# Will this change to a Trainium2 kernel pass its check?

The kernel runs 3 model parts in a row (loftr, citri, dsdec) on the 8 cores of one Trainium2 chip. It is written with Tile and Bass and kept as a source tree under src/, which a build step joins into one file. The check builds it, runs it in the instruction-level simulator with the race detector on, and compares the outputs with a reference. The source before the change passes.

## The change

~~~diff
--- a/src/citri/down.py
+++ b/src/citri/down.py
@@ -25,7 +25,6 @@
         if o == 0:
             stream.wait(nc.tensor, k, WDOWN)
             nc.tensor.wait_ge(k.small.bdown, 16)
-            nc.tensor.wait_ge(k.act, act)
             for i in range(8):
                 nc.tensor.matmul(out[i], a.brow[:, i // 4, i % 4 * 128:i % 4 * 128 + 128], a.pat[:], start=i == 0, stop=False, skip_group_check=True)
         elif o > 1:
--- a/src/citri/norm.py
+++ b/src/citri/norm.py
@@ -7,21 +7,19 @@
         engine.wait_ge(k.pe, pe - 2 + i)
         for src, b, c, m in conv.parts(a, i):
             copy(a.ub[:, b, c], src).then_inc(sem, 1)
-    n = u = n._replace(act=n.act + 4, dve=n.dve + 2)
-    n = fill(0, n)
-    nc.tensor.wait_ge(k.act, u.act)
-    nc.tensor.wait_ge(k.dve, u.dve)
-    n = norms.mean(k, n, a.ones10[:], 2, 128, [a.ub[:, b, :] for b in range(8)], a.mu2[:])
-    n = fill(1, n)
+    n = n._replace(act=n.act + 4, dve=n.dve + 2)
+    nc.tensor.wait_ge(k.act, n.act)
+    nc.tensor.wait_ge(k.dve, n.dve)
+    n = m = norms.mean(k, n, a.ones10[:], 2, 128, [a.ub[:, b, :] for b in range(8)], a.mu2[:])
+    n = fill(1, fill(0, n))
     spans = (slice(0, 3), slice(3, 6), slice(6, 8))
-    n = norms.center(k, n, [(src, a.c2[:, b, c], a.mu2[:, c], m) for i in range(3) for src, b, c, m in conv.parts(a, i)],
-                     [(a.c2[:, s, :], a.c2q[:, s, :], 2 * i + 2) for i, s in enumerate(spans)])
-    squares = n.act
+    n = c = norms.center(k, n, m.act, [(src, a.c2[:, b, cols], a.mu2[:, cols], count) for i in range(3) for src, b, cols, count in conv.parts(a, i)],
+                         [(a.c2[:, s, :], a.c2q[:, s, :], 2 * i + 2) for i, s in enumerate(spans)])
+    n = w = norms.weigh(k, n, a.c2, a.vc2, [(VEC["g_a"] + b, c.act - 2 + s // 3) for s, b in enumerate(ORDER)])
     n = fill(2, n)
-    n = norms.deviation(k, n, a.ones10[:], 3, 128, [(a.c2q[:, b, :], squares - 2 + b // 3) for b in range(8)], a.eps[:, 1:2], a.rs3[:])
-    act = n.act
+    n = d = norms.deviation(k, n, a.ones10[:], 3, 128, [(a.c2q[:, b, :], c.act - 2 + b // 3) for b in range(8)], a.eps[:, 1:2], a.rs3[:])
     n = fill(3, n)
-    return norms.scale(k, n, act, a.c2, a.rs3[:], a.h3, 128, a.vc2, [VEC["g_a"] + b for b in ORDER])
+    return norms.scale(k, n, d.act, w.dve, a.c2, a.rs3[:], a.h3, 128)
 def bias(k, n):
     k.nc.vector.wait_ge(k.act, n.act)
     bias = k.a.vc2[:, VEC["b_a"]:VEC["b_a"] + 8].rearrange("p (h q) -> p q h", h=2)
--- a/src/citri/up.py
+++ b/src/citri/up.py
@@ -13,7 +13,7 @@
         out = a.f32(o % 4)
         if o >= 4 or not own:
             nc.tensor.wait_ge(k.act, n.act + o - 3 if o >= 4 else free[o])
-        ready = [[(k.dve, dve - 7 + i), stream.landed(k, WUP + b // 4)] if own and o == 0 else [] for i, b in enumerate(ORDER)]
+        ready = [[(k.dve, dve - 1 + i // 4), stream.landed(k, WUP + b // 4)] if own and o == 0 else [] for i, b in enumerate(ORDER)]
         product(k, out[:, 0:width], ((block(a.wup, b, o), x[:, i, 0:width], *ready[i]) for i, b in enumerate(ORDER))).then_inc(k.pe, 1)
         if own:
             at = VEC["b_up"] + o
--- a/src/common/norms.py
+++ b/src/common/norms.py
@@ -7,15 +7,20 @@
     nc.scalar.wait_ge(k.pe, n.pe + 1)
     nc.scalar.copy(mu, out).then_inc(k.act, 1)
     return n._replace(pe=n.pe + 1, act=n.act + 1)
-def center(k, n, parts, squares):
+def center(k, n, act, parts, squares):
     nc = k.nc
-    nc.vector.wait_ge(k.act, n.act)
+    nc.vector.wait_ge(k.act, act)
     for src, out, mu, m in parts:
         nc.vector.tensor_tensor(out, src, spread(mu, 1, m), OP.subtract).then_inc(k.dve, 1)
     for src, out, after in squares:
         nc.scalar.wait_ge(k.dve, n.dve + after)
         nc.scalar.activation(out=out, in_=src, func=AF.Square).then_inc(k.act, 1)
     return n._replace(act=n.act + len(squares), dve=n.dve + len(parts))
+def weigh(k, n, c, vectors, blocks):
+    for b, (g, act) in enumerate(blocks):
+        k.nc.vector.wait_ge(k.act, act)
+        k.nc.vector.tensor_scalar(c[:, b, :], c[:, b, :], vectors[:, g:g + 1], None, OP.mult).then_inc(k.dve, 1)
+    return n._replace(dve=n.dve + len(blocks))
 def deviation(k, n, ones, bank, width, squares, eps, rstd):
     nc = k.nc
     out = k.a.f32(bank)[:, 0:width]
@@ -25,10 +30,11 @@
     nc.scalar.wait_ge(k.act, n.act + 1)
     nc.scalar.activation(out=rstd, in_=rstd, func=AF.Exp, scale=-0.5).then_inc(k.act, 1)
     return n._replace(pe=n.pe + 1, act=n.act + 2)
-def scale(k, n, act, c, rstd, out, width, vectors, gains):
-    nc = k.nc
-    nc.vector.wait_ge(k.act, act)
-    for b, g in enumerate(gains):
-        nc.vector.scalar_tensor_tensor(out[:, b, 0:width], c[:, b, :], vectors[:, g:g + 1], rstd, OP.mult, OP.mult).then_inc(k.dve, 1)
-    return n._replace(dve=n.dve + len(gains))
+def scale(k, n, act, dve, c, rstd, out, width):
+    m = c.shape[1] // 2
+    k.nc.vector.wait_ge(k.dve, dve)
+    k.nc.vector.wait_ge(k.act, act)
+    for s in (slice(0, m), slice(m, 2 * m)):
+        k.nc.vector.tensor_tensor(out[:, s, 0:width], c[:, s, :], spread(rstd, 1, m), OP.mult).then_inc(k.dve, 1)
+    return n._replace(dve=n.dve + 2)
 
--- a/src/dsdec/cache.py
+++ b/src/dsdec/cache.py
@@ -10,25 +10,26 @@
     k.nc.vector.tensor_copy(k.a.wukT[:].rearrange("p h c -> p (h c)"), k.a.bf(bank)).then_inc(k.dve, 1)
     return n._replace(dve=n.dve + 1)
 def turned(k, n, first, banks):
-    for i, (*pair, act, dve) in enumerate(banks):
+    for i, (*pair, one, two) in enumerate(banks):
         for h in range(2):
-            k.nc.tensor.wait_ge(*((k.dve, dve) if h else (k.act, act)))
+            k.nc.tensor.wait_ge(*(one, two)[h])
             if h == 0:
                 stream.wait(k.nc.tensor, k, LAT[first + i])
             cols = [slice(128 * (2 * h + c), 128 * (2 * h + c) + 128) for c in range(2)]
             transposes.turn(k, pair[h], ((k.a.lat[first + i][:, j, cols[c]], c * 512 + j * 128) for c in range(2) for j in range(4))).then_inc(k.pe, 1)
     return n._replace(pe=n.pe + 2 * len(banks))
-def copied(k, n, first, banks, pe, alone=False):
+def copied(k, n, first, banks, pe, alone=False, halves=(0, 1)):
     nc = k.nc
     act, dve = (nc.scalar, nc.scalar.copy, k.act), (nc.vector, nc.vector.tensor_copy, k.dve)
     for i, (*pair, _, _) in enumerate(banks):
-        for h, (engine, copy, sem) in enumerate((dve if alone else act, dve)):
+        for h in halves:
+            engine, copy, sem = (dve if alone else act, dve)[h]
             engine.wait_ge(k.pe, pe + 2 * i + h + 1)
             copy(k.a.latT[first + i][:, 2 * h:2 * h + 2, :].rearrange("p c s -> p (c s)"), k.a.bf(pair[h])).then_inc(sem, 1)
     m = len(banks)
-    return n._replace(act=n.act + (0 if alone else m), dve=n.dve + (2 * m if alone else m))
+    return n._replace(act=n.act + (0 if alone else m), dve=n.dve + (len(halves) * m if alone else m))
 def latents(k, n, first, banks):
-    banks = [(x, y, n.act + left, n.dve + left) for x, y, left in banks]
+    banks = [(x, y, (k.act, n.act + left), (k.dve, n.dve + left)) for x, y, left in banks]
     return copied(k, turned(k, n, first, banks), first, banks, n.pe)
 def rotary(k, n, banks):
     nc, a = k.nc, k.a
--- a/src/loftr/mlp.py
+++ b/src/loftr/mlp.py
@@ -14,14 +14,15 @@
     consts.warm(k, 1, 6)
     nc.tensor.wait_ge(k.act, n.act)
     nc.tensor.wait_ge(k.dve, n.dve)
-    n = norms.mean(k, n, a.ones5[:], 7, NP, [a.x1b[:, b, :] for b in range(4)], a.mu1[:])
+    n = m = norms.mean(k, n, a.ones5[:], 7, NP, [a.x1b[:, b, :] for b in range(4)], a.mu1[:])
     n = wait(n)
-    n = norms.center(k, n, [(half[h], a.c1[:, 2 * h:2 * h + 2, :], a.mu1[:], 2) for h in range(2)],
-                     [(a.c1[:, 2 * h:2 * h + 2, :], a.c1q[:, 2 * h:2 * h + 2, :], h + 1) for h in range(2)])
+    n = c = norms.center(k, n, m.act, [(half[h], a.c1[:, 2 * h:2 * h + 2, :], a.mu1[:], 2) for h in range(2)],
+                         [(a.c1[:, 2 * h:2 * h + 2, :], a.c1q[:, 2 * h:2 * h + 2, :], h + 1) for h in range(2)])
+    n = w = norms.weigh(k, n, a.c1, a.vc1, [(VEC["g_m"] + b, c.act - 1 + b // 2) for b in range(4)])
     n = filled(n)
-    n = norms.deviation(k, n, a.ones5[:], 0, NP, [(a.c1q[:, b, :], n.act - 1 + b // 2) for b in range(4)], a.eps[:, 0:1], a.rs2[:])
-    n = more(n)
-    return norms.scale(k, n, n.act, a.c1, a.rs2[:], a.h2, NP, a.vc1, [VEC["g_m"] + b for b in range(4)])
+    n = d = norms.deviation(k, n, a.ones5[:], 0, NP, [(a.c1q[:, b, :], c.act - 1 + b // 2) for b in range(4)], a.eps[:, 0:1], a.rs2[:])
+    n = more(n, m.act)
+    return norms.scale(k, n, d.act, w.dve, a.c1, a.rs2[:], a.h2, NP)
 def bias(k, n):
     k.nc.vector.wait_ge(k.act, n.act)
     k.nc.vector.tensor_copy(k.a.h2[:, :, NP:NP + 1], k.a.vc1[:, VEC["b_m"]:VEC["b_m"] + 4].unsqueeze(2)).then_inc(k.dve, 1)
@@ -33,7 +34,7 @@
         out = a.f32(1 + o % 4)
         if o >= 4:
             nc.tensor.wait_ge(k.act, n.act + o - 3)
-        product(k, out[:, 0:NP + 1], ((block(a.wmup, i, o), a.h2[:, i, :], *[(k.dve, n.dve - 3 + i)] * (o == 0)) for i in range(4))).then_inc(k.pe, 1)
+        product(k, out[:, 0:NP + 1], ((block(a.wmup, i, o), a.h2[:, i, :], *[(k.dve, n.dve - 1 + i // 2)] * (o == 0)) for i in range(4))).then_inc(k.pe, 1)
         at = VEC["b_mup"] + o
         nc.vector.wait_ge(k.pe, n.pe + o + 1)
         nc.vector.tensor_tensor(a.gb1[:, o:o + 1], out[:, NP:NP + 1], a.vc1[:, at:at + 1], OP.add).then_inc(k.dve, 1)
--- a/src/schedule.py
+++ b/src/schedule.py
@@ -75,10 +75,10 @@
         n = o = oproj.run(k, n, m.dve)
         n = mlp.bias(k, n)
         late = []
-        def more(n):
-            late.extend((n.pe, ((0, 7, n.act - 1, 0),)))
+        def more(n, act):
+            late.extend((n.pe, ((7, 0, (k.act, act), (k.act, n.act - 1)),)))
             return cache.turned(k, n, 1, late[1])
-        n = mlp.norm(k, n, *between(k, 0, (3, 4, 0, 0)), more)
+        n = mlp.norm(k, n, *between(k, 0, (3, 4, (k.act, 0), (k.act, 0))), more)
         n = mlp.up(k, n)
         n = cache.copied(k, n, 1, late[1], late[0], alone=True)
         vectors.vectors(k)
@@ -93,7 +93,7 @@
         c = n.pe
         n = norm2.bias(k, vectors.blank(k, n))
         k.nc.gpsimd.nop().then_inc(k.mark.begun, 1)
-        pe, one, two = [], ((4, 6, n.act + 5, 0),), []
+        pe, one, two = [], ((6, 4, (k.act, 0), (k.act, n.act + 6)),), []
         def fill(i, n):
             pe.append(n.pe)
             if i == 0:
@@ -101,8 +101,8 @@
             if i == 1:
                 return cache.turned(k, n, 2, one)
             if i == 2:
-                n = cache.copied(k, n, 2, one, pe[1], alone=True)
-                two.append((7, 4, 0, n.dve))
+                n = cache.copied(k, n, 2, one, pe[1], alone=True, halves=(0,))
+                two.append((7, 6, (k.act, 0), (k.dve, n.dve)))
                 return n
             k.nc.scalar.wait_ge(k.act, n.act)
             k.nc.scalar.nop().then_inc(k.mark.norm3, 1)
@@ -111,16 +111,16 @@
         n = norm2.run(k, n, c, fill)
         k.nc.vector.wait_ge(k.dve, n.dve)
         k.nc.vector.nop().then_inc(k.mark.h3, 1)
+        h3 = n.dve
+        n = cache.copied(k, n, 2, one, pe[1], alone=True, halves=(1,))
         k.nc.scalar.wait_ge(k.act, n.act)
         k.nc.scalar.nop().then_inc(k.mark.y0r, 1)
         close(k, n, "dense")
     k.tc.no_sync_barrier()
-    return n, pe[3], two
-def half(k, n, pe, two):
+    return n, h3, pe[3], two
+def half(k, n, dve, pe, two):
     with section(k, "pair", "01237", plan2.PAIR, ("gate", 3, "e2s psend", "45")):
         n = vectors.pad(k, n, k.a.wgate)
-        dve = n.dve
-        n = cache.copied(k, n, 3, two, pe)
         n = up.run(k, n, True, dve)
         n = vectors.gains(k, n, k.a.wq3, 0, 384, *(stream.landed(k, plan3.WQ + i) for i in range(stream.PIECES)))
         before = n.act
@@ -128,7 +128,7 @@
         stream.run(k, plan2.WSQ, [load2.squeeze(k), load3.keys(k), load2.excite(k)])
         load3.latent(k)
         n = up.run(k, n, False, free=[before - 3 + b for b in range(4)], between=down.rows(k, n, before))
-        n = n._replace(pe=n.pe + 1)
+        n = cache.copied(k, n._replace(pe=n.pe + 1), 3, two, pe)
         n = gate.sums(k, n, k.mark.gate)
         m, act = n, n.act
         n = down.partial(k, n, range(1), act)
~~~

## Review

No result precedes this one. The change reorders norm work, splits gains into norms.weigh, and moves lat transposes and copies between banks. This look asks how src/schedule.py orders the sections around the edited lines, which banks each section holds, and what runs between the moved copies.

~~~text
$ cat -n src/schedule.py | sed -n '1,80p'
1	from src.citri import conv, down, gate, pair, up
2	from src.citri import load as load2
3	from src.citri import norm as norm2
4	from src.citri import out as out2
5	from src.citri import plan as plan2
6	from src.common import consts, rows, stream
7	from src.common.kernel import START
8	from src.common.sections import close, section, solo
9	from src.dsdec import cache, context, final, latent, scores, vectors, weights
10	from src.dsdec import down as down3
11	from src.dsdec import load as load3
12	from src.dsdec import mlp as mlp3
13	from src.dsdec import oproj as oproj3
14	from src.dsdec import plan as plan3
15	from src.dsdec import query as query3
16	from src.loftr import kv, load, mlp, norm, oproj, out, query, state
17	from src.loftr import plan as plan1
18	def first(k):
19	    with section(k, "state", "01234567", plan1.STATE, ("state", 4, "ssend"), ("taps", 1, "vc2")):
20	        load.start(k)
21	        n = consts.fixed(k, START)
22	        n = kv.counts(k, state.blank(k, n))
23	        k.nc.tensor.wait_ge(k.dve, 1)
24	        consts.warm(k, 3, 38)
25	        n = g = norm.gains(k, n)
26	        consts.warm(k, 3, 8)
27	        n = s = norm.stats(k, n, 0)
28	        n = r = norm.rows(k, n, 0, s.act)
29	        consts.warm(k, 3, 24)
30	        n, ready = norm.blocks(k, n, 0, r.pe, g.act)
31	        n = load2.taps(k, n, k.mark.taps)
32	        n = s = norm.stats(k, n, 1)
33	        n = p = kv.first(k, n, 0, ready)
34	        n = u = norm.rows(k, n, 1, s.act)
35	        n = m = kv.low(k, n, 0, p.pe)
36	        n, ready = norm.blocks(k, n, 1, u.pe, g.act)
37	        n = e = kv.power(k, n, 0, m.dve)
38	        k.nc.tensor.wait_ge(k.pool, 3)
39	        n = p = kv.second(k, n, 0, ready)
40	        n = m = kv.low(k, n, 1, p.pe)
41	        n = kv.keys(k, n, 0, e.act)
42	        n = p = kv.first(k, n, 1)
43	        n = e = kv.power(k, n, 1, m.dve)
44	        n = kv.values(k, n, 0, p.pe)
45	        n = p = kv.second(k, n, 1)
46	        f = n
47	        n = kv.keys(k, n, 1, e.act)
48	        n = kv.values(k, n, 1, p.pe)
49	        consts.warm(k, 5, 4)
50	        kv.state(k, f, 0, k.mark.state)
51	        n = kv.state(k, n, 1, k.mark.state)
52	        n = query.project(k, n)
53	        n = consts.means(k, n)
54	        close(k, n, "state")
55	    return n
56	def between(k, b, bank):
57	    before = []
58	    def wait(n):
59	        before.append(n.pe)
60	        return cache.turned(k, n, b, (bank,))
61	    return wait, lambda n: cache.copied(k, n, b, (bank,), before[0], alone=True)
62	def second(k, n):
63	    a = k.a
64	    with section(k, "dense", "4567", plan1.DENSE + plan2.DENSE, ("begun", 1, "h3 y0r"), ("norm3", 1, "wup", "0123")):
65	        k.nc.sync.wait_ge(k.dve, n.dve - 3)
66	        up, rest = load.weights(k, "w_mup", "w_mdown")
67	        stream.run(k, plan1.WO, [*load.weights(k, "w_o"), load3.cache(k, 0), *stream.pieces(up), load3.cache(k, 1), *stream.pieces(rest)])
68	        n = conv.diagonals(k, n, range(8))
69	        n = down.begin(k, n)
70	        n = state.total(k, n)
71	        n = query.mix(k, n)
72	        m = n
73	        n = oproj.begin(k, n)
74	        n = load.columns(k, n)
75	        n = o = oproj.run(k, n, m.dve)
76	        n = mlp.bias(k, n)
77	        late = []
78	        def more(n):
79	            late.extend((n.pe, ((0, 7, n.act - 1, 0),)))
80	            return cache.turned(k, n, 1, late[1])
~~~

Lines 62 to 80 show section dense on banks 4567, with the norm3 mark over banks 0123. The rest of the order was not shown. This look asks what runs from the mlp to the pair section, and what follows half.

~~~text
$ cat -n src/schedule.py | sed -n '80,159p'
80	            return cache.turned(k, n, 1, late[1])
81	        n = mlp.norm(k, n, *between(k, 0, (3, 4, 0, 0)), more)
82	        n = mlp.up(k, n)
83	        n = cache.copied(k, n, 1, late[1], late[0], alone=True)
84	        vectors.vectors(k)
85	        n = vectors.turn(k, n)
86	        n = mlp.down(k, n)
87	        stream.run(k, plan2.WUP, [*load2.up(k), *(load3.cache(k, b) for b in range(2, 4))])
88	        stream.run(k, plan2.WDOWN, [load2.down(k, o.pe), *load3.queries(k)])
89	        down.bias(k)
90	        n, ready = conv.edges(k, n)
91	        n = load2.columns(k, vectors.columns(k, n, 2), 3)
92	        n = conv.run(k, n, ready)
93	        c = n.pe
94	        n = norm2.bias(k, vectors.blank(k, n))
95	        k.nc.gpsimd.nop().then_inc(k.mark.begun, 1)
96	        pe, one, two = [], ((4, 6, n.act + 5, 0),), []
97	        def fill(i, n):
98	            pe.append(n.pe)
99	            if i == 0:
100	                return out.copy(k, out.turn(k, n), n.pe + 2, (0,))
101	            if i == 1:
102	                return cache.turned(k, n, 2, one)
103	            if i == 2:
104	                n = cache.copied(k, n, 2, one, pe[1], alone=True)
105	                two.append((7, 4, 0, n.dve))
106	                return n
107	            k.nc.scalar.wait_ge(k.act, n.act)
108	            k.nc.scalar.nop().then_inc(k.mark.norm3, 1)
109	            k.nc.scalar.preload_act_table_set("gelu_apprx_tanh_and_others")
110	            return out.copy(k, cache.turned(k, n, 3, two), pe[0] + 2, (1, 2))
111	        n = norm2.run(k, n, c, fill)
112	        k.nc.vector.wait_ge(k.dve, n.dve)
113	        k.nc.vector.nop().then_inc(k.mark.h3, 1)
114	        k.nc.scalar.wait_ge(k.act, n.act)
115	        k.nc.scalar.nop().then_inc(k.mark.y0r, 1)
116	        close(k, n, "dense")
117	    k.tc.no_sync_barrier()
118	    return n, pe[3], two
119	def half(k, n, pe, two):
120	    with section(k, "pair", "01237", plan2.PAIR, ("gate", 3, "e2s psend", "45")):
121	        n = vectors.pad(k, n, k.a.wgate)
122	        dve = n.dve
123	        n = cache.copied(k, n, 3, two, pe)
124	        n = up.run(k, n, True, dve)
125	        n = vectors.gains(k, n, k.a.wq3, 0, 384, *(stream.landed(k, plan3.WQ + i) for i in range(stream.PIECES)))
126	        before = n.act
127	        stream.behind(k, 1)
128	        stream.run(k, plan2.WSQ, [load2.squeeze(k), load3.keys(k), load2.excite(k)])
129	        load3.latent(k)
130	        n = up.run(k, n, False, free=[before - 3 + b for b in range(4)], between=down.rows(k, n, before))
131	        n = n._replace(pe=n.pe + 1)
132	        n = gate.sums(k, n, k.mark.gate)
133	        m, act = n, n.act
134	        n = down.partial(k, n, range(1), act)
135	        n = gate.squeeze(k, n, k.mark.gate)
136	        n = vectors.gains(k, n, k.a.wkv, 0, 72, (k.small.latent, 16))
137	        n = down.partial(k, n, range(1, 8), act)
138	        close(k, n, "pair")
139	    return n
140	def third(k, n):
141	    a = k.a
142	    with section(k, "gate", "01234567", plan3.GATE, ("kvs", 1, "kvs"), ("qs", 2, "qs y1r")):
143	        stream.behind(k, 2)
144	        stream.run(k, plan3.LAT[4], load3.third(k))
145	        t = cache.turn_keys(k, n, 5)
146	        n = gate.excite(k, t, lambda n: cache.copy_keys(k, n, 5, t.pe))
147	        n = w = down.own(k, n, range(4))
148	        n = gate.forward(k, n)
149	        n = q = query3.project(k, n)
150	        n = query3.absorb(k, n, q, k.mark.qs, k.mark.kvs)
151	        n = down.gated(k, n, 0, w.pe)
152	        n = w = down.own(k, n, range(4, 8))
153	        k.nc.tensor.wait_ge(k.mark.qs, 2)
154	        k.nc.tensor.wait_ge(k.mark.kvs, 1)
155	        n = cache.rotary(k, n, (1, 2, 3))
156	        n = g = down.gated(k, n, 1, w.pe)
157	        n = cache.latents(k, n, 4, ((4, 0, 0), (5, 1, 0)))
158	        n = out2.turn(k, n, g.dve, k.mark.y1r)
159	        close(k, n, "gate")
~~~

Lines 96 to 137 answer the order: two is turned at line 110, and its copy moves from line 123 to after line 130, with banks 7 and 6 in place of 7 and 4. The function below half, third, opens the gate section. This look asks how down.py uses banks, act and the k.act wait that the change drops.

~~~text
$ cat -n src/citri/down.py | sed -n '1,70p'
1	from src.citri.config import NEXT, SUM, VEC
2	from src.citri.pair import HALF
3	from src.citri.plan import WDOWN
4	from src.common import stream
5	from src.common.gemm import block, product
6	from src.common.ops import AF, OP
7	W, BANK = 14, 5
8	def begin(k, n):
9	    a = k.a
10	    k.nc.gpsimd.memset(a.pat[:, 0:6], 1.0).then_inc(k.pool, 1)
11	    k.nc.gpsimd.memset(a.pat[:, 6:7], 128.0).then_inc(k.pool, 1)
12	    k.nc.gpsimd.memset(a.pat[:, 7:14], 0.0).then_inc(k.pool, 1)
13	    return n._replace(pool=n.pool + 3)
14	def bias(k):
15	    k.nc.sync.dma_start(out=k.a.brow[0:1, 0:2, :].rearrange("o i c -> o (i c)"), in_=k.ins["citri_b_down0"].rearrange("(o c) -> o c", o=1)).then_inc(k.small.bdown, 16)
16	def rows(k, n, act):
17	    nc, a = k.nc, k.a
18	    out = [a.f32(BANK)[:, o * W:o * W + W] for o in range(8)]
19	    def piece(i):
20	        nc.tensor.wait_ge(k.act, act + i + 1)
21	        for o in range(8):
22	            ins = nc.tensor.matmul(out[o], block(a.wdown, i, o), a.hid2[:, i, :, NEXT.start:SUM + 1:2], start=False, stop=i == 7, skip_group_check=True)
23	        return ins
24	    def between(o):
25	        if o == 0:
26	            stream.wait(nc.tensor, k, WDOWN)
27	            nc.tensor.wait_ge(k.small.bdown, 16)
28	            nc.tensor.wait_ge(k.act, act)
29	            for i in range(8):
30	                nc.tensor.matmul(out[i], a.brow[:, i // 4, i % 4 * 128:i % 4 * 128 + 128], a.pat[:], start=i == 0, stop=False, skip_group_check=True)
31	        elif o > 1:
32	            piece(o - 2)
33	        if o == 7:
34	            piece(6)
35	            piece(7).then_inc(k.pe, 1)
36	    return between
37	def partial(k, n, blocks, act):
38	    nc, a = k.nc, k.a
39	    for i, o in enumerate(blocks):
40	        out = a.f32(o % 4)[:, 0:128]
41	        if o >= 4:
42	            nc.tensor.wait_ge(k.act, act + o - 3)
43	        product(k, out, ((block(a.wdown, i, o), a.hid2[:, i, 1, 0:128]) for i in range(8))).then_inc(k.pe, 1)
44	        at = VEC["b_down"] + o
45	        bias = a.vc2[:, at:at + 1]
46	        (nc.scalar if o < 5 else nc.vector).wait_ge(k.pe, n.pe + i + 1)
47	        if o < 5:
48	            nc.scalar.activation(out=a.psend[:, o, :], in_=out, func=AF.Identity, bias=bias).then_inc(k.act, 1)
49	        else:
50	            nc.vector.tensor_scalar(a.psend[:, o, :], out, bias, None, OP.add).then_inc(k.dve, 1)
51	    late = sum(o >= 5 for o in blocks)
52	    return n._replace(pe=n.pe + len(blocks), act=n.act + len(blocks) - late, dve=n.dve + late)
53	def own(k, n, blocks):
54	    for o in blocks:
55	        out = k.a.f32(6 + o // 4)
56	        product(k, out[:, o % 4 * 128:o % 4 * 128 + 128], ((block(k.a.wdown, i, o), k.a.hid2[:, i, 0, 0:128]) for i in range(8)), start=o % 4 == 0, stop=False, shared=True)
57	        if o % 4 == 3:
58	            k.nc.tensor.wait_ge(k.pair.parts, HALF)
59	            k.nc.tensor.matmul(out[:], k.a.ident[:], k.a.precv[:, o - 3:o + 1, :], start=False, stop=True, skip_group_check=True).then_inc(k.pe, 1)
60	            n = n._replace(pe=n.pe + 1)
61	    return n
62	def gated(k, n, h, pe):
63	    a = k.a
64	    k.nc.vector.wait_ge(k.pe, pe)
65	    for o in range(4 * h, 4 * h + 4):
66	        src = a.f32(6 + h)[:, o % 4 * 128:o % 4 * 128 + 128]
67	        k.nc.vector.scalar_tensor_tensor(a.y1T[:, o, :], src, a.gl[:, 2, o:o + 1], a.y0o[:, o % 4, :], OP.mult, OP.add).then_inc(k.dve, 1)
68	    return n._replace(dve=n.dve + 4)
~~~

The lines answer that rows writes bank 5 (lines 7, 18, 22, 30), that line 28 is the wait dropped, and that own starts banks 6 and 7 (line 55). This look asks how section, close and solo place banks and order sections.

~~~text
$ cat -n src/common/sections.py | sed -n '1,80p'
1	CLOSERS = 4
2	def section(k, name, banks, names, *ready):
3	    done = {(getattr(k.fin, name), CLOSERS): k.a.pick(names, banks)} | {(getattr(k.mark, m), value): k.a.pick(*what) for m, value, *what in ready}
4	    return k.tc.tile_critical(name=name, done=done)
5	def solo(k, mark, *tensors):
6	    return k.tc.tile_critical(name=mark, done={(getattr(k.mark, mark), 1): list(tensors)})
7	def close(k, n, name):
8	    for engine, sem, count in ((k.nc.tensor, k.pe, n.pe), (k.nc.scalar, k.act, n.act), (k.nc.vector, k.dve, n.dve), (k.nc.gpsimd, k.pool, n.pool)):
9	        engine.wait_ge(sem, count)
10	        engine.nop().then_inc(getattr(k.fin, name), 1)
~~~

Lines 2 to 10 of sections.py answer it: done ties tiles and banks to a mark count or to fin at 4. The pair section lists 01237 and 45 but not bank 6, which the moved copy reads. Which lines in src use PSUM banks, brow, the sections' banks, or call second and half?

~~~text
$ grep -rnE 'brow|\.bf\(|f32\(|def pick|section\(|solo\(|half\(|second\(k, n\)|tile_critical' src
src/citri/down.py:15:    k.nc.sync.dma_start(out=k.a.brow[0:1, 0:2, :].rearrange("o i c -> o (i c)"), in_=k.ins["citri_b_down0"].rearrange("(o c) -> o c", o=1)).then_inc(k.small.bdown, 16)
src/citri/down.py:18:    out = [a.f32(BANK)[:, o * W:o * W + W] for o in range(8)]
src/citri/down.py:30:                nc.tensor.matmul(out[i], a.brow[:, i // 4, i % 4 * 128:i % 4 * 128 + 128], a.pat[:], start=i == 0, stop=False, skip_group_check=True)
src/citri/down.py:40:        out = a.f32(o % 4)[:, 0:128]
src/citri/down.py:55:        out = k.a.f32(6 + o // 4)
src/citri/down.py:66:        src = a.f32(6 + h)[:, o % 4 * 128:o % 4 * 128 + 128]
src/citri/gate.py:10:    y = a.f32(BANK)[:, 0:8 * W].rearrange("p (b j c) -> p b j c", b=8, j=2)
src/citri/gate.py:22:    out = a.f32(4)[:, 0:1]
src/citri/gate.py:42:        ins = nc.tensor.matmul(a.f32(4)[:, o:o + 1], a.wex[:, o * 128:o * 128 + 128], a.sqb[:], start=True, stop=True)
src/citri/gate.py:45:    nc.vector.tensor_tensor(a.gl[:, 1, :], a.f32(4)[:, 0:8], a.vc2[:, VEC["b_ex"]:VEC["b_ex"] + 8], OP.add).then_inc(k.dve, 1)
src/citri/plan.py:6:    "brow pat y0o gb2 h3 h3p hid2 vc2 wup wdown wsq wuk ysb wgate latT3 vc3 wq3 wkv wex "
src/citri/conv.py:29:        out = a.f32(BANKS[s // 3])[:, (s % 3) * CONV_N:(s % 3 + 1) * CONV_N]
src/citri/conv.py:37:    bank = a.f32(BANKS[i])[:, 0:m * CONV_N].rearrange("p (b c) -> p b c", b=m)
src/citri/up.py:13:        out = a.f32(o % 4)
src/citri/load.py:17:    k.nc.scalar.copy(k.a.vc2[:, 0:88], k.a.bf(7)[:, 0:88]).then_inc(mark, 1)
src/citri/out.py:5:        ins = nc.tensor.transpose(a.bf(6)[:, b * 128:b * 128 + 128], a.y1T[:, b, :], a.ident[:])
src/citri/out.py:8:    nc.scalar.copy(a.y1r[:], a.bf(6)).then_inc(mark, 1)
src/citri/pair.py:5:    with solo(k, "pair", k.a.h3[:], k.a.h3p[:], *tensors):
src/citri/pair.py:10:    with solo(k, "parts", k.a.psend[:], k.a.precv[:]):
src/schedule.py:19:    with section(k, "state", "01234567", plan1.STATE, ("state", 4, "ssend"), ("taps", 1, "vc2")):
src/schedule.py:62:def second(k, n):
src/schedule.py:64:    with section(k, "dense", "4567", plan1.DENSE + plan2.DENSE, ("begun", 1, "h3 y0r"), ("norm3", 1, "wup", "0123")):
src/schedule.py:119:def half(k, n, pe, two):
src/schedule.py:120:    with section(k, "pair", "01237", plan2.PAIR, ("gate", 3, "e2s psend", "45")):
src/schedule.py:142:    with section(k, "gate", "01234567", plan3.GATE, ("kvs", 1, "kvs"), ("qs", 2, "qs y1r")):
src/schedule.py:162:    with section(k, "attend", "01234567", plan3.ATTEND, ("mixs", 1, "mixs")):
src/schedule.py:203:    n, *two = second(k, n)
src/schedule.py:206:    n = half(k, n, *two)
src/schedule.py:211:    with solo(k, "y0", k.y0[:, :], a.y0r[:]):
src/schedule.py:216:    with solo(k, "rows1", k.y1[:, :], a.y1r[:]):
src/schedule.py:222:    with section(k, "project", "34", plan3.PROJECT, ("os", 1, "os")):
src/schedule.py:228:    with section(k, "mlp", "2356", plan3.MLP, ("hid3", 1, "hid3")):
src/schedule.py:236:    with solo(k, "y1", k.y1[:, :], a.y1r[:]):
src/schedule.py:240:    with section(k, "final", "01234", plan3.FINAL, *((f"out{q}", 1, f"y2r{q}") for q in range(4))):
src/common/arena.py:15:    ("e0", [128, 184], BF), ("edge", [128, 4], F32), ("eps", [128, 4], F32), ("brow", [128, 4, 512], BF),
src/common/arena.py:99:    def pick(self, names, banks=""):
src/common/arena.py:101:    def f32(self, i):
src/common/sections.py:2:def section(k, name, banks, names, *ready):
src/common/sections.py:4:    return k.tc.tile_critical(name=name, done=done)
src/common/sections.py:5:def solo(k, mark, *tensors):
(111 lines in all)
~~~

Line 203 unpacks h3 into two and line 206 passes it on, so the arguments match; arena.py line 15 places brow, and line 99 defines pick. The list of 111 lines is cut, so writers of brow rows remain open. How does the library treat a tile that a tile_critical touches but done omits?

~~~text
$ grep -rnE 'def tile_critical|done_|_done|critical.*(done|tile)|not.*in done|\bdone\b' lib/concourse
(library or docs, not printed)
~~~

The grep pointed to lib/concourse/tile_rust.pyi, lines 849 to 854, for the declaration of tile_critical with its done argument, and did not show how unlisted tiles behave. What do these lines say about accesses that done leaves out, such as bank 6 in section pair?

~~~text
$ cat -n lib/concourse/tile_rust.pyi | sed -n '846,922p'
(library or docs, not printed)
~~~

Those lines show the signature alone and did not show what happens to unlisted tiles. Bank 6 in the pair section stays open. What do the pages in docs/ say of done= in a tile_critical, of tiles it leaves out, and of who waits?

~~~text
$ grep -rnE 'done=|`done`' docs
(library or docs, not printed)
~~~

The grep pointed to docs/trainium-docs/programming-models/02-tile.md, lines 118 to 160. Line 160 says that a section with done= keeps its drains, with a warning, where the dict omits a tensor written in the context or one placed with alloc_sbuf_tensor_at, and also where a sem_clear or a dma_reset stands in the body. What do these lines rule for the bank 6 read in pair, which done omits?

~~~text
$ cat -n docs/trainium-docs/programming-models/02-tile.md | sed -n '116,166p'
(library or docs, not printed)
~~~

For a section with done=, line 153 answers that Tile holds back a body instruction until prior work on each tensor it uses is finished; line 160 answers that omitting a context-written tensor is one of the cases that keep the drains, with a warning. Hazards open: stale callers of norms and cache, banks 4, 5 and 6, the read of bank 6 against own, brow. Who calls these functions, and who writes banks?

~~~text
$ grep -rnE 'norms\.(center|scale|deviation)|cache\.(turned|copied|latents)|^BANKS|BANKS? = |brow|bf\([45b]|k\.bank|psum|self\.banks|\.pick|for b in banks|"(WUP|PAIR|DENSE)|^(PAIR|DENSE)|def spread|"c2"|"c1"|k\.mark\.gate|halves' src
src/citri/down.py:7:W, BANK = 14, 5
src/citri/down.py:15:    k.nc.sync.dma_start(out=k.a.brow[0:1, 0:2, :].rearrange("o i c -> o (i c)"), in_=k.ins["citri_b_down0"].rearrange("(o c) -> o c", o=1)).then_inc(k.small.bdown, 16)
src/citri/down.py:30:                nc.tensor.matmul(out[i], a.brow[:, i // 4, i % 4 * 128:i % 4 * 128 + 128], a.pat[:], start=i == 0, stop=False, skip_group_check=True)
src/citri/norm.py:17:    n = norms.center(k, n, [(src, a.c2[:, b, c], a.mu2[:, c], m) for i in range(3) for src, b, c, m in conv.parts(a, i)],
src/citri/norm.py:21:    n = norms.deviation(k, n, a.ones10[:], 3, 128, [(a.c2q[:, b, :], squares - 2 + b // 3) for b in range(8)], a.eps[:, 1:2], a.rs3[:])
src/citri/norm.py:24:    return norms.scale(k, n, act, a.c2, a.rs3[:], a.h3, 128, a.vc2, [VEC["g_a"] + b for b in ORDER])
src/citri/plan.py:2:DENSE = (
src/citri/plan.py:5:PAIR = (
src/citri/plan.py:6:    "brow pat y0o gb2 h3 h3p hid2 vc2 wup wdown wsq wuk ysb wgate latT3 vc3 wq3 wkv wex "
src/citri/conv.py:4:BANKS = (0, 1, 7)
src/main.py:5:    halves = {"citri_w_up0": (None, "hbm"), "citri_b_up0": ("hbm",), "citri_w_down0": ("hbm", None)}
src/main.py:7:    return halves | columns | {"dsdec_w_uk": (None, CORES, None), "dsdec_lat_past": (CORES, None, None), "dsdec_rot_past": (CORES, None, None)}
src/schedule.py:60:        return cache.turned(k, n, b, (bank,))
src/schedule.py:61:    return wait, lambda n: cache.copied(k, n, b, (bank,), before[0], alone=True)
src/schedule.py:80:            return cache.turned(k, n, 1, late[1])
src/schedule.py:83:        n = cache.copied(k, n, 1, late[1], late[0], alone=True)
src/schedule.py:102:                return cache.turned(k, n, 2, one)
src/schedule.py:104:                n = cache.copied(k, n, 2, one, pe[1], alone=True)
src/schedule.py:110:            return out.copy(k, cache.turned(k, n, 3, two), pe[0] + 2, (1, 2))
src/schedule.py:123:        n = cache.copied(k, n, 3, two, pe)
src/schedule.py:132:        n = gate.sums(k, n, k.mark.gate)
src/schedule.py:135:        n = gate.squeeze(k, n, k.mark.gate)
src/schedule.py:157:        n = cache.latents(k, n, 4, ((4, 0, 0), (5, 1, 0)))
src/common/arena.py:3:BANKS = 8
src/common/arena.py:15:    ("e0", [128, 184], BF), ("edge", [128, 4], F32), ("eps", [128, 4], F32), ("brow", [128, 4, 512], BF),
src/common/arena.py:24:    ("qT", [128, 4, 184], BF), ("mixT", [128, 4, 184], BF), ("x1b", [128, 4, 184], BF), ("c1", [128, 4, 184], BF), ("c1q", [128, 4, 184], BF),
src/common/arena.py:29:    ("ub", [128, 8, 128], BF), ("c2", [128, 8, 128], BF), ("c2q", [128, 8, 128], BF), ("mu2", [128, 128], F32), ("rs3", [128, 128], F32),
src/common/arena.py:74:    put("psend", spots["c2"][0], PSEND, 2048)
src/common/arena.py:98:        self.bank = [nc.alloc_psum_tensor(f"bank{i}", [128, 512], F32) for i in range(BANKS)]
src/common/arena.py:100:        return [getattr(self, n)[:] for n in names.split()] + [self.bank[int(b)][:] for b in banks]
src/common/sections.py:3:    done = {(getattr(k.fin, name), CLOSERS): k.a.pick(names, banks)} | {(getattr(k.mark, m), value): k.a.pick(*what) for m, value, *what in ready}
src/common/consts.py:9:    for t, v in ((a.ones5[:], 1 / 512), (a.brow[:], 0.0), (a.e0[:], 0.0)):
src/common/consts.py:47:    nc.scalar.activation(out=out, in_=a.bf(bank)[:, 0:count], func=AF.Copy).then_inc(k.act, 1)
src/common/transposes.py:4:        ins = k.nc.tensor.transpose(k.a.bf(bank)[0:m, at:at + n], src, k.a.ident[0:n, 0:n])
src/common/ops.py:6:def spread(ap, dim, n):
src/loftr/norm.py:37:        src = a.bf(4 * t + b // 2)[:, b % 2 * 128:b % 2 * 128 + m]
src/loftr/query.py:14:            ins = product(k, out, [(block(a.brow, 2, b), a.e0[:])] + [(block(a.wq, i, b), a.hT[:, i, 0:NP]) for i in range(4)])
src/loftr/kv.py:10:    pieces = [(a.e0[:, 0:128], a.brow[:, i, :], (sem, 32))] + [(a.hT[:, b, 0:128], w[:, b, :], *ready[b:b + 1]) for b in range(4)]
src/loftr/kv.py:18:            x, y = (a.hT[:, j - 1, at:at + SPLIT], w[:, j - 1, cols]) if j else (a.e0[:, 0:SPLIT], a.brow[:, i, cols])
src/loftr/mlp.py:19:    n = norms.center(k, n, [(half[h], a.c1[:, 2 * h:2 * h + 2, :], a.mu1[:], 2) for h in range(2)],
(51 lines in all)
~~~

The list, cut at 40 of 51 lines, shows norms.center called in src/citri/norm.py and src/loftr/mlp.py, norms.deviation in the first of them, banks 0, 1 and 7 named at conv.py line 4, and brow paired with 0.0 at consts.py line 9. Does gate.py order the moved bank 6 copy on the vector engine before the tensor engine reaches down.own?

~~~text
$ cat -n src/citri/gate.py | sed -n '1,60p'
1	from src.citri.config import NEXT, VEC
2	from src.citri.down import BANK, W
3	from src.citri.plan import WEX, WSQ
4	from src.common import exchange, stream
5	from src.common.ops import AF, AX, OP, spread
6	from src.common.gemm import product
7	ROWS, X, SQ = slice(0, 96), slice(96, 120), 120
8	def sums(k, n, mark):
9	    nc, a = k.nc, k.a
10	    y = a.f32(BANK)[:, 0:8 * W].rearrange("p (b j c) -> p b j c", b=8, j=2)
11	    nc.gpsimd.wait_ge(k.pool, n.pool)
12	    nc.gpsimd.tensor_copy(a.e2s[:, X].rearrange("p (b c) -> p b c", b=4), a.y0o[:, :, NEXT]).then_inc(mark, 1)
13	    nc.vector.wait_ge(k.pe, n.pe)
14	    with nc.allow_low_precision(reason="sums of all positions as operands of PE"):
15	        nc.vector.tensor_reduce(a.ysb[:], y[:, :, :, 6], AX.X, OP.add).then_inc(k.dve, 1)
16	    nc.vector.tensor_copy(a.e2s[:, ROWS].rearrange("p (b j c) -> p b j c", b=8, j=2), y[:, :, :, 0:6]).then_inc(mark, 1)
17	    return n._replace(dve=n.dve + 1)
18	def squeeze(k, n, mark):
19	    nc, a = k.nc, k.a
20	    stream.wait(nc.tensor, k, WSQ)
21	    nc.tensor.wait_ge(k.dve, n.dve)
22	    out = a.f32(4)[:, 0:1]
23	    product(k, out, ((a.wsq[:, i, :], a.ysb[:, i:i + 1]) for i in range(8))).then_inc(k.pe, 1)
24	    nc.vector.wait_ge(k.pe, n.pe + 1)
25	    nc.vector.tensor_copy(a.e2s[:, SQ:SQ + 1], out).then_inc(mark, 1)
26	    return n._replace(pe=n.pe + 1)
27	def gather(k):
28	    exchange.broadcast(k.tc, (k.a.e2r[:], k.a.e2s[:], exchange.GATHER))
29	def excite(k, n, more):
30	    nc, a = k.nc, k.a
31	    nc.vector.tensor_reduce(a.sq[:, 0:1], a.e2r[:, :, SQ], AX.X, OP.add).then_inc(k.dve, 1)
32	    nc.scalar.wait_ge(k.dve, n.dve + 1)
33	    nc.scalar.activation(out=a.sqb[:], in_=a.sq[:, 0:1], func=AF.Relu, scale=1 / 1024, bias=a.vc2[:, VEC["b_sq"]:VEC["b_sq"] + 1]).then_inc(k.act, 1)
34	    parts = a.e2r[:, :, ROWS].rearrange("p (q h) (b j c) -> p h j b q c", h=2, b=8, j=2)
35	    for h in range(2):
36	        out = a.x3f[:].rearrange("p b (q h c) -> p h b q c", q=4, h=2)[:, h]
37	        nc.vector.tensor_tensor(out, parts[:, h, 0], parts[:, 1 - h, 1], OP.add).then_inc(k.dve, 1)
38	    n, act = more(n._replace(act=n.act + 1, dve=n.dve + 3)), n.act + 1
39	    stream.wait(nc.tensor, k, WEX)
40	    nc.tensor.wait_ge(k.act, act)
41	    for o in range(8):
42	        ins = nc.tensor.matmul(a.f32(4)[:, o:o + 1], a.wex[:, o * 128:o * 128 + 128], a.sqb[:], start=True, stop=True)
43	    ins.then_inc(k.pe, 1)
44	    nc.vector.wait_ge(k.pe, n.pe + 1)
45	    nc.vector.tensor_tensor(a.gl[:, 1, :], a.f32(4)[:, 0:8], a.vc2[:, VEC["b_ex"]:VEC["b_ex"] + 8], OP.add).then_inc(k.dve, 1)
46	    nc.scalar.wait_ge(k.dve, n.dve + 1)
47	    nc.scalar.activation(out=a.gl[:, 1, :], in_=a.gl[:, 1, :], func=AF.Tanh, scale=0.5).then_inc(k.act, 1)
48	    nc.scalar.preload_act_table_set("natural_log_exp_and_others")
49	    nc.vector.wait_ge(k.act, n.act + 1)
50	    nc.vector.scalar_tensor_tensor(a.gl[:, 2, :], a.gl[:, 1, :], 1.0, a.gl[:, 0, :], OP.add, OP.mult).then_inc(k.dve, 1)
51	    return n._replace(pe=n.pe + 1, act=n.act + 1, dve=n.dve + 2)
52	def forward(k, n):
53	    nc, a = k.nc, k.a
54	    x = a.e2r[:, :, X].rearrange("p r (b c) -> p b r c", b=4)
55	    t = a.x3f[:].rearrange("p b (r c) -> p b r c", r=8)
56	    out = a.x3[:].rearrange("p b (r c) -> p b r c", r=8)
57	    nc.vector.wait_ge(k.dve, n.dve)
58	    nc.vector.tensor_tensor(a.x3f[:], a.x3f[:], spread(a.gl[:, 2, :], 2, 48), OP.mult).then_inc(k.dve, 1)
59	    nc.vector.wait_ge(k.dve, n.dve + 1)
60	    for h in range(2):
~~~

Lines 21 and 15 of gate.py answer yes: squeeze holds the tensor engine for the vector count that sums reaches after the moved bank 6 copy, so bank 6 is read before own. Still open: out.turn and out.copy against banks 4 and 6. Which banks and engines does src/loftr/out.py use?

~~~text
$ cat -n src/loftr/out.py | sed -n '1,50p'
1	from src.citri.config import OWN_IN
2	from src.common import transposes
3	C = (152, 32)
4	PIECES = ((OWN_IN[0], 4, 0, 0), (C, 5, 0, 0), (OWN_IN[1], 5, 512, 32))
5	def turn(k, n):
6	    for i, ((first, m), bank, at, _) in enumerate(PIECES):
7	        ins = transposes.turn(k, bank, ((k.a.y0c[:, b, first:first + m], at + b * 128) for b in range(4)))
8	        if i != 1:
9	            ins.then_inc(k.pe, 1)
10	    return n._replace(pe=n.pe + 2)
11	def copy(k, n, pe, pieces):
12	    for i in pieces:
13	        (_, m), bank, at, row = PIECES[i]
14	        k.nc.scalar.wait_ge(k.pe, pe - 1 + min(i, 1))
15	        k.nc.scalar.copy(k.a.y0r[row:row + m, min(i, 1), :], k.a.bf(bank)[:m, at:at + 512]).then_inc(k.act, 1)
16	    return n._replace(act=n.act + len(pieces))
17	def places(k, every):
18	    return [[(every[96 + 116 * r:212 + 116 * r, :], k.a.y0r[0:116, 0, :]), (every[12 * r:12 * r + 12, :], k.a.y0r[32:44, 1, :]),
19	             (every[1024 + 32 * r:1056 + 32 * r, :], k.a.y0r[0:32, 1, :])] for r in range(8)]
20	SPANS = ((12, 96), (212, 1024), (1056, 1280))
~~~

Lines 4 and 15 of out.py answer it: piece 0 is in bank 4, pieces 1 and 2 in bank 5, each copied by the scalar engine; bank 6 is not used there. Still open: the drain that the omitted bank 6 may bring in pair, and the unread code of up.py and pair.py. Does the changed kernel pass?

## Verdict

1. The change puts mean before fill 0 and 1, splits gains into norms.weigh, swaps banks 4 and 6 for latents, delays latent copies in two places and drops one wait in down.py.
2. Bank 4: out.py lines 4 and 15 read it on the scalar engine. Four ub copies, one mean copy and one piece copy give n.act + 6, the new wait. Bank 6 comes first with wait 0; mean's waits on n.act and n.dve stand ahead, and out.py does not use bank 6.
3. weigh overwrites c2 or c1 after the Square counts; scale waits for w.dve and d.act.
4. Bank 7 (conv.py line 4) is read by center; deviation waits for the squares before fill 3 writes it. Bank 6 then waits for n.dve after its copy.
5. Bank 5, without line 28: out copies 1 and 2 end before dense closes; schedule.py line 64 lists bank 5, so Tile adds the wait (02-tile.md line 153).
6. Bank 6 is read in pair but absent from its list. gate.py line 21 waits on the vector count after that copy, before own writes. Line 160 of the page says drains stay, with a warning, for an omitted tensor that the context writes; a cycle from them is the largest risk, unread and still open, but unlikely.
7. Schedule lines 203 and 206 pass h3 on. up.py and pair.py were not opened. Likely it passes.

Forecast: passes.

## The check

~~~text
tile_stack_loftr_citri_dsdec.py: 49 modules, 1736 lines
Relative error of output 0 in the simulator: 2.839e-03
Relative error of output 1 in the simulator: 3.354e-03
Relative error of output 2 in the simulator: 4.728e-03
1 passed
~~~

## What the pass rests on

The check printed 1 passed, with relative errors 2.839e-03, 3.354e-03 and 4.728e-03, as forecast; src/ now holds the changed kernel. The in-place gains of weigh rest on one wait per block. What do the lines of src/common/norms.py show about which accesses that wait separates, and about any other order between them?

~~~text
$ cat -n src/common/norms.py | sed -n '1,42p'
1	from src.common.ops import AF, OP, spread
2	from src.common.gemm import product
3	def mean(k, n, ones, bank, width, rounded, mu):
4	    nc = k.nc
5	    out = k.a.f32(bank)[:, 0:width]
6	    product(k, out, ((ones, r) for r in rounded)).then_inc(k.pe, 1)
7	    nc.scalar.wait_ge(k.pe, n.pe + 1)
8	    nc.scalar.copy(mu, out).then_inc(k.act, 1)
9	    return n._replace(pe=n.pe + 1, act=n.act + 1)
10	def center(k, n, act, parts, squares):
11	    nc = k.nc
12	    nc.vector.wait_ge(k.act, act)
13	    for src, out, mu, m in parts:
14	        nc.vector.tensor_tensor(out, src, spread(mu, 1, m), OP.subtract).then_inc(k.dve, 1)
15	    for src, out, after in squares:
16	        nc.scalar.wait_ge(k.dve, n.dve + after)
17	        nc.scalar.activation(out=out, in_=src, func=AF.Square).then_inc(k.act, 1)
18	    return n._replace(act=n.act + len(squares), dve=n.dve + len(parts))
19	def weigh(k, n, c, vectors, blocks):
20	    for b, (g, act) in enumerate(blocks):
21	        k.nc.vector.wait_ge(k.act, act)
22	        k.nc.vector.tensor_scalar(c[:, b, :], c[:, b, :], vectors[:, g:g + 1], None, OP.mult).then_inc(k.dve, 1)
23	    return n._replace(dve=n.dve + len(blocks))
24	def deviation(k, n, ones, bank, width, squares, eps, rstd):
25	    nc = k.nc
26	    out = k.a.f32(bank)[:, 0:width]
27	    product(k, out, ((ones, s, (k.act, after)) for s, after in squares)).then_inc(k.pe, 1)
28	    nc.scalar.wait_ge(k.pe, n.pe + 1)
29	    nc.scalar.activation(out=rstd, in_=out, func=AF.Ln, bias=eps).then_inc(k.act, 1)
30	    nc.scalar.wait_ge(k.act, n.act + 1)
31	    nc.scalar.activation(out=rstd, in_=rstd, func=AF.Exp, scale=-0.5).then_inc(k.act, 1)
32	    return n._replace(pe=n.pe + 1, act=n.act + 2)
33	def scale(k, n, act, dve, c, rstd, out, width):
34	    m = c.shape[1] // 2
35	    k.nc.vector.wait_ge(k.dve, dve)
36	    k.nc.vector.wait_ge(k.act, act)
37	    for s in (slice(0, m), slice(m, 2 * m)):
38	        k.nc.vector.tensor_tensor(out[:, s, 0:width], c[:, s, :], spread(rstd, 1, m), OP.mult).then_inc(k.dve, 1)
39	    return n._replace(dve=n.dve + 2)
~~~

The read answers that line 21 waits for the Square of line 17 to read c before line 22 overwrites that block in place; between lines 17 and 22 these lines show no other order. This edit removes line 21 alone. Does the kernel then fail with a data race, and on which accesses?

Line 21 of src/common/norms.py keeps the vector engine from multiplying a block of c in place at line 22 until the scalar engine has squared it at line 17. The variance must come from values without gains. Lines 16 and 17 order Square after center only, and nothing else there orders the multiplication after Square. Without line 21 the vector engine runs on from center into weigh, so the read and the overwrite of c1 or c2 are unordered, and the race detector should stop the run, likely at c1 in the mlp norm.

~~~diff
--- a/src/common/norms.py
+++ b/src/common/norms.py
@@ -18,7 +18,6 @@
     return n._replace(act=n.act + len(squares), dve=n.dve + len(parts))
 def weigh(k, n, c, vectors, blocks):
     for b, (g, act) in enumerate(blocks):
-        k.nc.vector.wait_ge(k.act, act)
         k.nc.vector.tensor_scalar(c[:, b, :], c[:, b, :], vectors[:, g:g + 1], None, OP.mult).then_inc(k.dve, 1)
     return n._replace(dve=n.dve + len(blocks))
 def deviation(k, n, ones, bank, width, squares, eps, rstd):
~~~

Data race: the race detector reports a RaceCondition between accesses to c1, likely the vector multiplication at line 22 of src/common/norms.py and the scalar Square at line 17 or the vector subtraction at line 14.

~~~text
tile_stack_loftr_citri_dsdec.py: 49 modules, 1735 lines
E   concourse.bass_interp.WorkerRaceCondition: Worker process crashed during simulation: 1 (exit code 1), 2 (exit code 1), 3 (exit code 1), 4 (exit code 1), 5 (exit code 1), 6 (exit code 1), 7 (exit code 1), 8 (exit code 1)
E   Worker 1 raised bass_rust.RaceCondition: Single-core race (core 0)
E   READ(timed_kernel/c1_131) without proper synchronization with prior op WRITE(timed_kernel/c1_131) which is DVE instruction #39, but this READ is only synchronized with DVE instructions through #38.
E   Prior Instruction I-707 : DVE TensorTensor wait:S[at_act]>=24 out=[dt.bfloat16@timed_kernel/c1_131_set:[[736, 128], [1, 368]]] in=[dt.float32@bank5_set:[[512, 128], [1, 368]], dt.float32@timed_kernel/mu1_133_set:[[184, 128], [0, 2], [1, 184]]] op=AluOpType.subtract  update:S[at_dve]++1 layer=timed_kernel
E   Current Instruction I-713 : DVE TensorScalarPtr out=[dt.bfloat16@timed_kernel/c1_131_set:[[736, 128], [1, 184]]] in=[dt.bfloat16@timed_kernel/c1_131_set:[[736, 128], [1, 184]], dt.float32@timed_kernel/vc1_104_set+8:[[28, 128], [1, 1]]] op0=AluOpType.mult reverse0=False op1=AluOpType.bypass reverse1=False apply_transpose=False is_tensor_scalar_addr=False is_scalar_tensor_tensor=False is_tensor_tensor_scan=False negate_second_output=False  update:S[at_dve]++1 layer=timed_kernel
E   Prior WRITE AP: PhysicalAccessPattern(ap=[[736, 128], [1, 368]], offset=0, dtype=dt.bfloat16, dynamic_ap_info=None, memref='timed_kernel/c1_131', memsetref='timed_kernel/c1_131_set', shape_register=None, bass_ap=None)
E   Current READ AP: PhysicalAccessPattern(ap=[[736, 128], [1, 184]], offset=0, dtype=dt.bfloat16, dynamic_ap_info=None, memref='timed_kernel/c1_131', memsetref='timed_kernel/c1_131_set', shape_register=None, bass_ap=None)
E   Shadow view of prior WRITE:400
E   Shadow view of current READ:407
E   Prior Instruction Traceback:
E     File "test_sim_stack_loftr_citri_dsdec.py", line 1161, in test_tile_stack_loftr_citri_dsdec
E       _rtest()
E     File "test_sim_stack_loftr_citri_dsdec.py", line 867, in test_tile_stack_loftr_citri_dsdec
E       _ret = tile_stack_loftr_citri_dsdec_kernel(tc, ins, outs)
E     File "src/main.py:9, in tile_stack_loftr_citri_dsdec_kernel
E       schedule__run(common_kernel__Kernel(tc, ins, outs))
E     File "src/schedule.py:203, in schedule__run
E       n, *two = schedule__second(k, n)
E     File "src/schedule.py:81, in schedule__second
E       n = loftr_mlp__norm(k, n, *schedule__between(k, 0, (3, 4, (k.act, 0), (k.act, 0))), more)
E     File "src/loftr/mlp.py:19, in loftr_mlp__norm
E       n = c = common_norms__center(k, n, m.act, [(half[h], a.c1[:, 2 * h:2 * h + 2, :], a.mu1[:], 2) for h in range(2)],
E     File "src/common/norms.py:14, in common_norms__center
E       nc.vector.tensor_tensor(out, src, common_ops__spread(mu, 1, m), common_ops__OP.subtract).then_inc(k.dve, 1)
E   Current Instruction Traceback:
E     File "test_sim_stack_loftr_citri_dsdec.py", line 1161, in test_tile_stack_loftr_citri_dsdec
E       _rtest()
E     File "test_sim_stack_loftr_citri_dsdec.py", line 867, in test_tile_stack_loftr_citri_dsdec
E       _ret = tile_stack_loftr_citri_dsdec_kernel(tc, ins, outs)
E     File "src/main.py:9, in tile_stack_loftr_citri_dsdec_kernel
E       schedule__run(common_kernel__Kernel(tc, ins, outs))
E     File "src/schedule.py:203, in schedule__run
E       n, *two = schedule__second(k, n)
E     File "src/schedule.py:81, in schedule__second
E       n = loftr_mlp__norm(k, n, *schedule__between(k, 0, (3, 4, (k.act, 0), (k.act, 0))), more)
E     File "src/loftr/mlp.py:21, in loftr_mlp__norm
E       n = w = common_norms__weigh(k, n, a.c1, a.vc1, [(loftr_config__VEC["g_m"] + b, c.act - 1 + b // 2) for b in range(4)])
E     File "src/common/norms.py:21, in common_norms__weigh
E       k.nc.vector.tensor_scalar(c[:, b, :], c[:, b, :], vectors[:, g:g + 1], None, common_ops__OP.mult).then_inc(k.dve, 1)
E   caused by RuntimeError: in instruction I-713: OpDebugInfo(OpDebugInfoData { op_name: None, tensorizer_id: None, filename: Some("tile_stack_loftr_citri_dsdec.py"), lineno: Some(574), bass_funcname: Some("common_norms__weigh"), kernel_name: Some("test_tile_stack_loftr_citri_dsdec:timed_kernel"), 
E   (The other workers' errors are in this exception's `raised`, and on stderr.)
1 failed
~~~

## Why

In src/common/norms.py, weigh multiplies in place, on the vector engine, the blocks of c that center's subtraction wrote there. The k.act wait at line 21 orders the two: Square waits on k.dve for the subtraction, and weigh waits for Square's count. With that line the check passed; without it the run raised RaceCondition on c1: the multiplication's read was not synchronized with the subtraction's write, DVE instruction #39, though both are DVE instructions. The runs do not isolate the other pair, Square's read and the overwrite, nor c2, the bank swaps, bank 6 missing from pair's list, or the wait dropped in down.py. In these runs, the vector engine's read of centered c1 held behind a k.act wait reached through Square's wait on k.dve, and failed without one.

Read before the verdict: src/schedule.py:1-80, src/schedule.py:80-159, src/citri/down.py:1-70, src/common/sections.py:1-80, lib/concourse/tile_rust.pyi:846-922, docs/trainium-docs/programming-models/02-tile.md:116-166, src/citri/gate.py:1-60, src/loftr/out.py:1-50.
